# Will this change to a Trainium2 kernel pass its check?

The kernel runs 3 model parts in a row (loftr, wavlm, wan) on the 8 cores of one Trainium2 chip. It is written with Tile and Bass and kept as a source tree under src/, which a build step joins into one file. The check builds it, runs it in the instruction-level simulator with the race detector on, and compares the outputs with a reference. The source before the change passes.

## The change

~~~diff
--- a/src/common/exchange.py
+++ b/src/common/exchange.py
@@ -1,4 +1,3 @@
-from src.common.order import after
 from src.common.types import BF16, CORES
 GROUP = [list(range(CORES))]
 class Exchange:
@@ -45,11 +44,9 @@
     k.nc.sync.dma_start(out=tile[:].rearrange("p r c -> p (r c)"), in_=k.live[name + "_hbm"][:, :])
 def by_token(rows, tiles):
     return rows[:, :].rearrange("(t m) c -> m t c", t=tiles)
-def store(k, queue, out, rows, gate=""):
+def store(k, queue, out, rows):
     n = out.shape[1] // 2
     with k.tc.If(k.pids[queue] == 0):
         for at in (slice(0, n), slice(n, 2 * n)):
-            one = queue.dma_start(out=out[:, at], in_=rows[:, at])
-            if gate:
-                after(k.tc, one, k.exchange.arrived[gate], "the exchange has the DMA engines to itself")
+            queue.dma_start(out=out[:, at], in_=rows[:, at])
 
--- a/src/loftr/mlp.py
+++ b/src/loftr/mlp.py
@@ -59,7 +59,7 @@
     k.exchange.send(0, SLOTS, yT[:].rearrange("p k t -> p (k t)"))
     k.exchange.close()
 def send_output(k):
-    k.exchange.send(1, TILE_MAJOR_ROWS, k.live["loftr.y"][:], by_token(k.live["loftr.y_all"], TILES), sizes=dict(t=TILES, j=16))
+    k.exchange.send("loftr.y_all", TILE_MAJOR_ROWS, k.live["loftr.y"][:], by_token(k.live["loftr.y_all"], TILES), sizes=dict(t=TILES, j=16))
 def output(k):
-    store(k, k.nc.sync, k.outs[0][:, :], k.live["loftr.y_all"][:, :], gate="wavlm.y_all")
+    store(k, k.nc.sync, k.outs[0][:, :], k.live["loftr.y_all"][:, :])
 
--- a/src/loftr/plan.py
+++ b/src/loftr/plan.py
@@ -29,7 +29,7 @@
     Buf("loftr.h2T", (6, TOKENS), BF16, "loftr.up", "loftr.up"),
     Buf("loftr.zh", (6, TOKENS), F32, "loftr.up", "loftr.up", bufs=2),
     Buf("loftr.hid", (12, TOKENS), BF16, "loftr.up", "loftr.down"),
-    Buf("loftr.y", (D,), BF16, "loftr.down", "wavlm.out", rows=TOKENS),
+    Buf("loftr.y", (D,), BF16, "loftr.down", "wan.up", rows=TOKENS),
     Buf("loftr.yT", (6, 64), BF16, "loftr.down", "wavlm.attn"),
 ]
 EXCHANGES = {"loftr.mix": ("loftr.mix_in",), "loftr.y": ("wavlm.hT",)}
--- a/src/schedule.py
+++ b/src/schedule.py
@@ -30,7 +30,7 @@
     ),
     "loftr.out": (mlp.out_projection, fill(1)),
     "loftr.up": (tables(GELU), mlp.up),
-    "loftr.down": (mlp.down, tables(LOGS), opened("wavlm.mix"), mlp.send_output, turn_vectors, rope.tables, fill(1)),
+    "loftr.down": (mlp.down, tables(LOGS), opened("wavlm.mix"), turn_vectors, rope.tables, fill(1)),
     "wavlm.qkv": (
         load("wavlm.w_o", "wavlm.w_up", "wavlm.w_down", "wan.w_mod/a", "wan.w_ck"), wavlm_qkv.qkv,
     ),
@@ -78,11 +78,11 @@
     "wan.crossout": (wan_out.cross_out,),
     "wan.gather": (
         wan_out.gather_rows, close, fetched("wan.h2a", "wan.h2b"), load("wan.w_down"),
-        opened("wan.parts"), enter.send_output, tables(GELU),
+        opened("wan.parts"), mlp.send_output, enter.send_output, tables(GELU),
         mod.gate5, wan_mlp.bias_rows, fill(3.5),
     ),
     "wan.up": (wan_mlp.up, wan_mlp.residual),
-    "wan.down": (arrived("wavlm.y_all"), mlp.output, wavlm_mlp.output, wan_mlp.down),
+    "wan.down": (arrived("loftr.y_all"), arrived("wavlm.y_all"), mlp.output, wavlm_mlp.output, wan_mlp.down),
     "wan.reduce": (wan_mlp.reduce,),
     "wan.end": (wan_mlp.output,),
 }
--- a/src/wan/plan.py
+++ b/src/wan/plan.py
@@ -107,7 +107,7 @@
     "wan.stats": ("wan.stat_k_all", "wan.cstat_all", "wan.stat_q_all"),
     "wan.mix": ("wan.mod/b", "wan.cv_hbm", "wan.ck_hbm", "wan.mix_all"),
     "wan.h2": ("wan.h2a_hbm", "wan.h2b_hbm"),
-    "wan.parts": ("wavlm.y_all", *(f"wan.parts_{tile}" for tile in range(4)), "wan.y_01", "wan.y_2", "wan.y_3"),
+    "wan.parts": ("loftr.y_all", "wavlm.y_all", *(f"wan.parts_{tile}" for tile in range(4)), "wan.y_01", "wan.y_2", "wan.y_3"),
 }
 SHARED = {
     **{f"wan.{name}_hbm": (128, 8 * 6 * TOKENS) for name in ("h2a", "h2b")}, "wan.ck_hbm": (128, 8 * 512), "wan.cv_hbm": (128, 8 * 512),
--- a/src/wavlm/plan.py
+++ b/src/wavlm/plan.py
@@ -35,7 +35,7 @@
     Buf("wavlm.y", (HALF,), BF16, "wavlm.reduce", "wan.up"),
 ]
 EXCHANGES = {
-    "wavlm.mix": ("wavlm.mix_all", "loftr.y_all"),
+    "wavlm.mix": ("wavlm.mix_all",),
     "wavlm.h2": ("wavlm.h2T",),
     "wavlm.parts": ("wan.mod/a", "wavlm.parts"),
 }
~~~

## Review

The diff renames the exchange slot of loftr.y_all from 1 to a name, moves its send to wan.gather and drops the gate in store. This read of src/common/exchange.py, the first file of the diff, asks how send and close count their semaphores and slots, and what a string as first argument of send means.

~~~text
$ cat -n src/common/exchange.py | sed -n '1,55p'
1	from src.common.order import after
2	from src.common.types import BF16, CORES
3	GROUP = [list(range(CORES))]
4	class Exchange:
5	    def __init__(self, k, buffers, shared):
6	        self.k, self.buffers, self.shared = k, buffers, shared
7	        self.arrived = {}
8	        self.sent = {}
9	        self.open_name = None
10	    def open(self, name, stream=None):
11	        k = self.k
12	        for b in self.buffers[name]:
13	            k.live[b] = self._in_hbm(b) if b in self.shared else k.sbuf(b)
14	        outs = [self._all(b) for b in self.buffers[name]]
15	        self.open_name, self.block = name, k.tc.collective(replica_groups=GROUP, shared_outs=outs, sems=len(outs), stream=stream)
16	        self.cc = self.block.__enter__()
17	        self.incs = {b: (sem, 0) for b, sem in zip(self.buffers[name], self.cc.sems)}
18	    def _in_hbm(self, name):
19	        return self.k.nc.dram_tensor(name.replace(".", "_"), list(self.shared[name]), BF16, addr_space="Shared")
20	    def _all(self, name):
21	        return self.k.live[name][:, :] if name in self.shared else self.k.live[name][:]
22	    def send(self, buf, form, src, dst=None, **more):
23	        name = self.buffers[self.open_name][buf] if isinstance(buf, int) else buf
24	        dst, (sem, inc) = self.k.live[name][:] if dst is None else dst, self.incs[name]
25	        self.incs[name] = sem, inc + self.cc.remote_dma_broadcast_einops(dst, src, remote_sem=sem, **form, **more)
26	        self.sent[self.open_name] = self.sent[name] = self.cc.last_trigger
27	    def wait(self, *names):
28	        for name in names:
29	            wait = self.cc.wait_inc(*self.incs.pop(name), acquire=[self._all(name)])
30	            self.arrived.setdefault(self.open_name, wait)
31	            self.arrived[name] = wait
32	    def close(self):
33	        self.wait(*self.incs)
34	        self.block.__exit__(None, None, None)
35	        self.open_name = None
36	SLOTS = dict(repeat="R p c -> S p R c")
37	ROWS = dict(repeat="R (j t) c -> S (R j) t c")
38	TILE_MAJOR_ROWS = dict(repeat="R (t j) c -> S (R j) t c")
39	SWAP_COLUMNS = dict(rearrange="R p S c -> S p R c")
40	SWAP_ROWS = dict(rearrange="R (S j) t c -> S (R j) t c")
41	def gather(k, name, src):
42	    k.exchange.send(name + "_hbm", SLOTS, src, k.live[name + "_hbm"][:, :].rearrange("p (r c) -> p r c", r=CORES))
43	def fetch(k, name):
44	    k.live[name] = tile = k.sbuf(name)
45	    k.nc.sync.dma_start(out=tile[:].rearrange("p r c -> p (r c)"), in_=k.live[name + "_hbm"][:, :])
46	def by_token(rows, tiles):
47	    return rows[:, :].rearrange("(t m) c -> m t c", t=tiles)
48	def store(k, queue, out, rows, gate=""):
49	    n = out.shape[1] // 2
50	    with k.tc.If(k.pids[queue] == 0):
51	        for at in (slice(0, n), slice(n, 2 * n)):
52	            one = queue.dma_start(out=out[:, at], in_=rows[:, at])
53	            if gate:
54	                after(k.tc, one, k.exchange.arrived[gate], "the exchange has the DMA engines to itself")
~~~

The lines show that open allocates each listed buffer, in HBM if it is in shared, otherwise by k.sbuf, and gives one semaphore per buffer; send looks a string up in incs. Following the buffers and exchanges that the diff touches, this grep asks where loftr.y, loftr.y_all, wavlm.y_all, wan.parts and wavlm.mix are placed, sent and waited for.

~~~text
$ grep -rnE 'y_all|loftr\.y"|wavlm\.y"|"wan\.parts|wan\.y_|"wavlm\.mix|send_output|mlp\.output|"wan\.out"|wavlm\.out' src
src/wan/mlp.py:75:                k.exchange.send(f"wan.parts_{tile}", SWAP, t[f"wan.part_{tile}"][:], sizes=dict(j=16))
src/wan/mlp.py:78:        k.exchange.wait(f"wan.parts_{tile}")
src/wan/mlp.py:81:                part = t[f"wan.parts_{tile}"][:, HALF * h + 384 * c : HALF * h + 384 * c + 384]
src/wan/mlp.py:84:        name = "wan.y_01" if tile < 2 else f"wan.y_{tile}"
src/wan/mlp.py:99:    k.exchange.wait("wan.y_01")
src/wan/mlp.py:104:    for name, lo in (("wan.y_01", 0), ("wan.y_2", 256)):
src/wan/mlp.py:108:        queue.dma_start(out=k.outs[2][384:512, at], in_=k.live["wan.y_3"][:, at])
src/wan/plan.py:15:    *quarters("o", D, *[("wan.x", "wan.out")] * 2, *[("wan.qk", "wan.out")] * 2),
src/wan/plan.py:35:    Buf("wan.gate2", (HALF,), F32, "wan.gates", "wan.out"),
src/wan/plan.py:75:    Buf("wan.mix_all", (16, TOKENS), BF16, "wan.qk", "wan.out"),
src/wan/plan.py:79:    Buf("wan.x2", (HALF,), F32, "wan.out", "wan.crossout"),
src/wan/plan.py:80:    Buf("wan.x2b", (HALF,), BF16, "wan.out", "wan.queries"),
src/wan/plan.py:96:    *(Buf(f"wan.parts_{tile}", (D,), BF16, "wan.gather", "wan.reduce") for tile in range(4)),
src/wan/plan.py:102:    Buf("wan.y_3", (D,), BF16, "wan.gather", "wan.end"),
src/wan/plan.py:110:    "wan.parts": ("wavlm.y_all", *(f"wan.parts_{tile}" for tile in range(4)), "wan.y_01", "wan.y_2", "wan.y_3"),
src/wan/plan.py:114:    "wan.y_01": (256, D), "wan.y_2": (128, D),
src/wan/enter.py:8:    y, xn, x = t["wavlm.y"], k.sbuf("wan.xn"), k.sbuf("wan.x")
src/wan/enter.py:17:def send_output(k):
src/wan/enter.py:20:        rows = by_token(t["wavlm.y_all"], 4)[:, :, 384 * h : 384 * h + 384]
src/wan/enter.py:21:        k.exchange.send("wavlm.y_all", ROWS, t["wavlm.y"][p, :], rows, sizes=dict(t=4, j=16), exact_deps=True)
src/wan/enter.py:26:            k.nc.sync.dma_start(out=res[to, 384 * h : 384 * h + 384], in_=k.live["wavlm.y"][p, :])
src/wavlm/mlp.py:44:    t["wavlm.y"], gains = k.sbuf("wavlm.y"), t["wavlm.gains"]
src/wavlm/mlp.py:45:    halves.scale_rows(k, t["wavlm.y"][:], ps[:], mean, rstd, gains[:, 2, :], gains[:, 3, :], k.sbuf("wavlm.z2")[:])
src/wavlm/mlp.py:47:    store(k, k.nc.sync, k.outs[1][:, :], k.live["wavlm.y_all"][:, :])
src/wavlm/plan.py:8:    Buf("wavlm.w_o", (6, D), BF16, "loftr.qkv", "wavlm.out"),
src/wavlm/plan.py:22:    Buf("wavlm.mix", (8, TOKENS), BF16, "wavlm.attn", "wavlm.gather"),
src/wavlm/plan.py:23:    Buf("wavlm.mix_all", (8, TOKENS), BF16, "loftr.down", "wavlm.out"),
src/wavlm/plan.py:24:    Buf("wavlm.xn", (HALF,), BF16, "wavlm.out", "wavlm.gather"),
src/wavlm/plan.py:35:    Buf("wavlm.y", (HALF,), BF16, "wavlm.reduce", "wan.up"),
src/wavlm/plan.py:38:    "wavlm.mix": ("wavlm.mix_all", "loftr.y_all"),
src/wavlm/plan.py:42:SHARED = {"wavlm.y_all": (512, D)}
src/wavlm/attention.py:9:        self.k, self.mix, self.soft = k, k.sbuf("wavlm.mix"), Softmax(k, 1, "wavlm_soft")
src/wavlm/load.py:8:LOADS = [Load(f"wavlm.w_{name}", own=128) for name in "qkv"] + [Load("wavlm.w_o", gate="loftr.y"), Load("wavlm.w_up"), Load("wavlm.w_down")]
src/wavlm/out.py:10:    mix, w, rows, ps = t["wavlm.mix_all"], t["wavlm.w_o"], t["wavlm.rows"], k.psum([128, HALF])
src/wavlm/out.py:12:    halves.project(k, ps, [k.consts.order[0:80, :]], lambda _, h: t["loftr.y"][:, HALF * h : HALF * (h + 1)], stop=False)
src/schedule.py:29:        opened("loftr.y"), fill(1.4),
src/schedule.py:33:    "loftr.down": (mlp.down, tables(LOGS), opened("wavlm.mix"), mlp.send_output, turn_vectors, rope.tables, fill(1)),
src/schedule.py:38:        wavlm_attention.attend, batch("memory", "sync", wan_load.memory, gate="wavlm.mix"), load("wan.w_cv"),
src/schedule.py:41:    "wavlm.out": (wavlm_out.out_projection,),
src/schedule.py:75:    "wan.out": (wan_out.out_projection,),
(52 lines in all)
~~~

The grep gave wavlm.y_all in SHARED at src/wavlm/plan.py:42, a read of loftr.y at src/wavlm/out.py:12, and wan.y_01 waited for at src/wan/mlp.py:99; its list was cut, so the loftr placement was not shown. Following the new lifetime of loftr.y, this read of the loftr plan asks what its last stage, shared set and neighbours are.

~~~text
$ cat -n src/loftr/plan.py | sed -n '1,50p'
1	from src.common.arena import Buf
2	from src.common.types import BF16, F32, PART
3	from src.loftr.config import D, HIDDEN, TILES, TOKENS
4	BUFS = [
5	    *(Buf(f"loftr.w_{name}", (6, 128), BF16, "start", "loftr.attn") for name in "qkv"),
6	    Buf("loftr.w_o", (6, D), BF16, "start", "loftr.out"),
7	    Buf("loftr.w_mup:0", (3, HIDDEN), BF16, "start", "loftr.up"),
8	    Buf("loftr.w_mup:1", (3, HIDDEN), BF16, "start", "loftr.up"),
9	    Buf("loftr.w_mdown:0", (6, D), BF16, "loftr.attn", "loftr.down"),
10	    Buf("loftr.w_mdown:1", (6, D), BF16, "loftr.attn", "loftr.down"),
11	    Buf("loftr.rows", (D,), BF16, "start", "loftr.down"),
12	    Buf("loftr.causal", (128,), BF16, "start", "loftr.attn"),
13	    Buf("loftr.x_all", (D,), BF16, "start", "loftr.attn", bufs=TILES),
14	    Buf("loftr.x", (D,), BF16, "start", "loftr.out", rows=TOKENS),
15	    Buf("loftr.junk", (D,), BF16, "loftr.qkv", "loftr.qkv"),
16	    Buf("loftr.hT", (6, TILES * PART), BF16, "loftr.qkv", "loftr.attn"),
17	    Buf("loftr.e", (256,), F32, "loftr.qkv", "loftr.attn", bufs=4),
18	    Buf("loftr.qT", (TILES * PART,), BF16, "loftr.qkv", "loftr.attn"),
19	    Buf("loftr.kT", (TILES * PART,), BF16, "loftr.qkv", "loftr.attn"),
20	    Buf("loftr.v", (TILES, 2, 65), BF16, "start", "loftr.attn"),
21	    Buf("loftr.k_rows", (4, 128), BF16, "loftr.qkv", "loftr.attn"),
22	    Buf("loftr.s", (2, TILES, 128), BF16, "loftr.qkv", "loftr.attn"),
23	    Buf("loftr.state", (2, 65), BF16, "loftr.qkv", "loftr.attn", bufs=2),
24	    Buf("loftr.root", (256,), F32, "loftr.qkv", "loftr.attn", bufs=2),
25	    Buf("loftr.mix", (8, TOKENS), BF16, "loftr.attn", "loftr.up"),
26	    Buf("loftr.mix_in", (8, TOKENS), BF16, "start", "loftr.out"),
27	    Buf("loftr.x2", (D,), F32, "loftr.out", "loftr.down", rows=TOKENS),
28	    Buf("loftr.x2n", (D,), BF16, "loftr.out", "loftr.up", rows=TOKENS),
29	    Buf("loftr.h2T", (6, TOKENS), BF16, "loftr.up", "loftr.up"),
30	    Buf("loftr.zh", (6, TOKENS), F32, "loftr.up", "loftr.up", bufs=2),
31	    Buf("loftr.hid", (12, TOKENS), BF16, "loftr.up", "loftr.down"),
32	    Buf("loftr.y", (D,), BF16, "loftr.down", "wavlm.out", rows=TOKENS),
33	    Buf("loftr.yT", (6, 64), BF16, "loftr.down", "wavlm.attn"),
34	]
35	EXCHANGES = {"loftr.mix": ("loftr.mix_in",), "loftr.y": ("wavlm.hT",)}
36	SHARED = {"loftr.y_all": (TILES * PART, D)}
~~~

Following the Buf entry of loftr.y in the diff, whose last stage moves from wavlm.out to wan.up, this grep over src asks where Buf entries are turned into addresses and where gates on arrived or sent are looked up by name.

~~~text
$ grep -rnE 'class (Arena|Buf|Load)|Buf\b.*=|def (sbuf|place|release|free|opened|arrived|close|fetched|batch|load)\b|\.arrived|\.sent\b|last_trigger|loftr.y_all' src
src/wan/plan.py:25:    Buf("wan.twice", (4, 64, 2), BF16, "start", "loftr.down", bufs=2),
src/wan/plan.py:58:    Buf("wan.sq", (2, 512), BF16, "wan.qk", "wan.qk", bufs=2),
src/wan/plan.py:68:    Buf("wan.t1", (512,), BF16, "wan.qk", "wan.v", bufs=2),
src/wan/plan.py:69:    Buf("wan.t2", (512,), BF16, "wan.qk", "wan.v", bufs=2),
src/wan/plan.py:72:    Buf("wan.p", (1, 512), BF16, "wan.attn", "wan.attn", bufs=3),
src/wan/plan.py:73:    Buf("wan.pT", (4, 512), BF16, "wan.attn", "wan.attn", bufs=2),
src/wan/plan.py:83:    Buf("wan.junk", (384,), F32, "wan.queries", "wan.queries", bufs=2),
src/wan/plan.py:85:    Buf("wan.cp", (1, MEMORY), BF16, "wan.cross", "wan.cross", bufs=3),
src/wan/plan.py:86:    Buf("wan.cpT", (2, 128), BF16, "wan.cross", "wan.cross", bufs=2),
src/wan/plan.py:90:    Buf("wan.h2t", (3, 2, TOKENS), BF16, "wan.gather", "wan.gather", bufs=2),
src/wan/plan.py:94:    Buf("wan.hid", (512,), BF16, "wan.up", "wan.down", bufs=HTILES),
src/wan/plan.py:101:    Buf("wan.y", (HALF,), BF16, "wan.down", "wan.end", bufs=4),
src/wavlm/plan.py:12:    Buf("wavlm.gain_rows", (D,), BF16, "start", "wavlm.attn", rows=4),
src/wavlm/plan.py:20:    Buf("wavlm.p", (1, 256), BF16, "wavlm.attn", "wavlm.attn", bufs=4),
src/wavlm/plan.py:21:    Buf("wavlm.pT", (2, 2, 128), BF16, "wavlm.attn", "wavlm.attn", bufs=4),
src/wavlm/plan.py:31:    Buf("wavlm.hid", (512,), BF16, "wavlm.mlp", "wavlm.mlp", bufs=3),
src/wavlm/plan.py:38:    "wavlm.mix": ("wavlm.mix_all", "loftr.y_all"),
src/common/arena.py:8:class Buf:
src/common/arena.py:24:def place(bufs):
src/common/arena.py:44:class Arena:
src/common/arena.py:51:    def sbuf(self, name, rows=None):
src/common/stream.py:9:class Load:
src/common/stream.py:29:            after(k.tc, section, k.exchange.sent[gate], "the exchange has the DMA engines to itself")
src/common/stream.py:57:            after(k.tc, section, k.exchange.sent[load.gate], "the exchange has the DMA engines to itself")
src/common/steps.py:2:def load(*names):
src/common/steps.py:4:def opened(name, stream=None):
src/common/steps.py:10:def batch(name, queue, *adders, gate=""):
src/common/steps.py:19:def close(k):
src/common/steps.py:21:def arrived(name):
src/common/steps.py:23:def fetched(*names):
src/common/exchange.py:7:        self.arrived = {}
src/common/exchange.py:8:        self.sent = {}
src/common/exchange.py:26:        self.sent[self.open_name] = self.sent[name] = self.cc.last_trigger
src/common/exchange.py:30:            self.arrived.setdefault(self.open_name, wait)
src/common/exchange.py:31:            self.arrived[name] = wait
src/common/exchange.py:32:    def close(self):
src/common/exchange.py:54:                after(k.tc, one, k.exchange.arrived[gate], "the exchange has the DMA engines to itself")
src/common/kernel.py:37:    def batch(self, queue, name):
src/loftr/mlp.py:62:    k.exchange.send(1, TILE_MAJOR_ROWS, k.live["loftr.y"][:], by_token(k.live["loftr.y_all"], TILES), sizes=dict(t=TILES, j=16))
src/loftr/mlp.py:64:    store(k, k.nc.sync, k.outs[0][:, :], k.live["loftr.y_all"][:, :], gate="wavlm.y_all")
(52 lines in all)
~~~

The loftr plan showed loftr.y_all in SHARED at line 36 and loftr.y still ending at wavlm.out at line 32; the grep pointed to place at src/common/arena.py:24. The hazards are shared SBUF bytes or overflow from the longer loftr.y, the lost store gate, the semaphore count and the queue order. This read asks how place assigns addresses and stages.

~~~text
$ cat -n src/common/arena.py | sed -n '1,80p'
1	import re
2	from dataclasses import dataclass
3	from src.common.stages import at
4	from src.common.types import F32, PART
5	SBUF_BYTES = 209_000
6	BANK = 2048
7	@dataclass(frozen=True)
8	class Buf:
9	    name: str
10	    shape: tuple
11	    dtype: object
12	    first: str
13	    last: str
14	    bufs: int = 1
15	    rows: int = PART
16	    @property
17	    def bytes(self):
18	        n = 4 if self.dtype == F32 else 2
19	        for d in self.shape:
20	            n *= d
21	        return -(-n // 32) * 32
22	    def meets(self, other):
23	        return at(self.first) <= at(other.last) and at(other.first) <= at(self.last)
24	def place(bufs):
25	    placed = []
26	    for b in sorted(bufs, key=lambda b: (-b.bytes * b.bufs, b.name)):
27	        size, low = b.bytes * b.bufs, 0
28	        for start, end, _ in sorted((s, e, o.name) for s, e, o in placed if b.meets(o)):
29	            if start - low >= size:
30	                break
31	            low = max(low, end)
32	        placed.append((low, low + size, b))
33	    top = max(e for _, e, _ in placed)
34	    assert top <= SBUF_BYTES, f"the plan needs {top} bytes of a partition"
35	    return {b.name: s for s, _, b in placed}, top
36	class Live(dict):
37	    def __init__(self, bufs):
38	        super().__init__()
39	        self.bufs, self.stage = bufs, "start"
40	    def __getitem__(self, name):
41	        b = self.bufs.get(name)
42	        assert b is None or at(b.first) <= at(self.stage) <= at(b.last), f"{name} in {self.stage}: planned for {b.first} ... {b.last}"
43	        return super().__getitem__(name)
44	class Arena:
45	    def __init__(self, tc, pool, psum, bufs):
46	        self.tc, self.pool, self.banks = tc, pool, psum
47	        self.bufs = {b.name: b for b in bufs}
48	        assert len(self.bufs) == len(bufs), "two buffers of one name"
49	        self.offsets, self.top = place(bufs)
50	        self.live = Live(self.bufs)
51	    def sbuf(self, name, rows=None):
52	        b = self.bufs[name]
53	        assert at(b.first) <= at(self.live.stage) <= at(b.last), f"{name} taken in {self.live.stage}: planned for {b.first} ... {b.last}"
54	        shape = [rows or b.rows, *b.shape]
55	        return self.pool.tile(shape, b.dtype, name=re.sub(r"\W", "_", name), tag=name, bufs=b.bufs, offset=self.offsets[name])
56	    def psum(self, shape, dtype=F32, kind="one"):
57	        return self.banks.tile(shape, dtype, name="ps_" + kind, tag=kind, **KINDS[kind])
58	KINDS = {
59	    "one": dict(offset=0, bufs=7), "five": dict(offset=0, bufs=5), "sums": dict(offset=5 * BANK, bufs=2),
60	    "warm": dict(offset=7 * BANK, bufs=1),
61	}
~~~

That read also leaves open the order of stages and of sends inside wan.parts. Following mlp.send_output, the stage entry wan.gather and arrived in the diff, this read of src/schedule.py asks what runs before the moved send and wait.

~~~text
$ cat -n src/schedule.py | sed -n '1,80p'
1	from concourse import mybir
2	from src.common import consts, vectors, warm
3	from src.common.kernel import Kernel
4	from src.common.stages import STAGES
5	from src.common.steps import arrived, batch, close, fetched, fill, ident, load, opened, other_tables, step, tables, turn_vectors, vectors_of
6	from src.loftr import attention, load as loftr_load, mlp, plan as loftr_plan
7	from src.wan import attention as wan_attention, cross, enter, fold, load as wan_load, memory, mlp as wan_mlp, mod
8	from src.wan import out as wan_out, plan as wan_plan, qkv as wan_qkv, rope
9	from src.wavlm import attention as wavlm_attention, load as wavlm_load, mlp as wavlm_mlp, out as wavlm_out
10	from src.wavlm import plan as wavlm_plan, qkv as wavlm_qkv
11	PLAN = [*consts.BUFS, *warm.BUFS, *vectors.BUFS, *loftr_plan.BUFS, *wavlm_plan.BUFS, *wan_plan.BUFS]
12	LOADS = [*loftr_load.LOADS, *wavlm_load.LOADS, *wan_load.LOADS]
13	EXCHANGES = {**loftr_plan.EXCHANGES, **wavlm_plan.EXCHANGES, **wan_plan.EXCHANGES}
14	SHARED = {**loftr_plan.SHARED, **wavlm_plan.SHARED, **wan_plan.SHARED}
15	ORDERED = {getattr(mybir.EngineType, e) for e in ("SP", "PE", "DVE", "Activation", "Pool")}
16	LOGS, EXPS, GELU = "natural_log_exp_and_others", "exp_and_others", "gelu_apprx_tanh_and_others"
17	WORK = {
18	    "start": (
19	        loftr_load.tokens, tables(LOGS), batch("first", "scalar", ident, vectors_of("first"), loftr_load.small),
20	        load("loftr.w_k"), batch("own", "sync", vectors_of("own"), loftr_load.own), load("loftr.w_q", "loftr.w_v", "loftr.w_o"),
21	        batch("rows", "sync", loftr_load.rows), load("loftr.w_mup:0", "loftr.w_mup:1"),
22	        batch("later", "sync", vectors_of("later"), wavlm_load.small, wan_load.small),
23	        opened("loftr.mix"), fill(2.8),
24	    ),
25	    "loftr.qkv": (attention.heads,),
26	    "loftr.attn": (
27	        attention.attend, load("loftr.w_mdown:0", "loftr.w_mdown:1", "wavlm.w_q", "wavlm.w_k", "wavlm.w_v"),
28	        batch("tables", "sync", other_tables, wan_load.angles, wavlm_load.positions),
29	        opened("loftr.y"), fill(1.4),
30	    ),
31	    "loftr.out": (mlp.out_projection, fill(1)),
32	    "loftr.up": (tables(GELU), mlp.up),
33	    "loftr.down": (mlp.down, tables(LOGS), opened("wavlm.mix"), mlp.send_output, turn_vectors, rope.tables, fill(1)),
34	    "wavlm.qkv": (
35	        load("wavlm.w_o", "wavlm.w_up", "wavlm.w_down", "wan.w_mod/a", "wan.w_ck"), wavlm_qkv.qkv,
36	    ),
37	    "wavlm.attn": (
38	        wavlm_attention.attend, batch("memory", "sync", wan_load.memory, gate="wavlm.mix"), load("wan.w_cv"),
39	        opened("wavlm.h2"), wavlm_load.gains, fill(1),
40	    ),
41	    "wavlm.out": (wavlm_out.out_projection,),
42	    "wavlm.gather": (
43	        wavlm_out.gather_rows, close, load("wan.w_k", "wan.w_q", "wan.w_mod:0/b"), opened("wavlm.parts"),
44	        tables(EXPS), mod.silu, memory.columns, wavlm_out.residual_rows, step(mod.modulation, "a"),
45	        step(mod.send, "a"), memory.values, tables(GELU), fill(1.5),
46	    ),
47	    "wavlm.mlp": (wavlm_mlp.mlp, close, opened("wan.x"), tables(LOGS)),
48	    "wan.mod": (load("wan.w_v", "wan.w_mod:1/b"), memory.keys, fill(1.4)),
49	    "wan.memory": (),
50	    "wavlm.reduce": (step(wavlm_mlp.reduce, fold.gain_and_bias), step(fold.scaled, "k")),
51	    "wavlm.end": (),
52	    "wan.x": (enter.enter, load("wan.w_o|0", "wan.w_o|1"), opened("wan.stats")),
53	    "wan.values": (
54	        step(fold.weights, "k"), step(fold.weights, "q"), fold.column_biases, step(mod.modulation, "b"), step(fold.weights, "v"), fold.row_bias,
55	        fill(2.4),
56	    ),
57	    "wan.qk": (
58	        wan_qkv.rows_copy, step(wan_qkv.project, "k", 0), step(wan_qkv.project, "k", 1), step(wan_qkv.stats, "k"), step(rope.turn, "k", 0),
59	        step(rope.send_stats, "stat_k", "cstat"),
60	        step(wan_qkv.project, "q", 0), step(rope.turn, "k", 1), step(wan_qkv.project, "q", 1), step(wan_qkv.stats, "q"), step(rope.turn, "q", 0),
61	        step(rope.send_stats, "stat_q"), close, opened("wan.mix"), step(mod.send, "b"),
62	        load("wan.w_o|2", "wan.w_o|3", "wan.w_cq|0", "wan.w_cq|2"), enter.residual,
63	    ),
64	    "wan.v": (
65	        step(rope.turn, "q", 1), step(wan_qkv.values, (0, 1, 2)), rope.key_scale, memory.key_roots, step(rope.scale_key, 0),
66	        step(rope.scale_key, 1),
67	    ),
68	    "wan.rope": (rope.query_scale,),
69	    "wan.attn": (wan_attention.attend,),
70	    "wan.gates": (
71	        close, load("wan.w_cq|1", "wan.w_cq|3"), memory.fetch,
72	        load("wan.w_co|0", "wan.w_co|2", "wan.w_co|1", "wan.w_co|3", "wan.w_up|0", "wan.w_up|2", "wan.w_up|1", "wan.w_up|3"),
73	        opened("wan.h2"), fill(3), mod.gate2, step(mod.gain, 4),
74	    ),
75	    "wan.out": (wan_out.out_projection,),
76	    "wan.queries": (cross.queries,),
77	    "wan.cross": (cross.cross,),
78	    "wan.crossout": (wan_out.cross_out,),
79	    "wan.gather": (
80	        wan_out.gather_rows, close, fetched("wan.h2a", "wan.h2b"), load("wan.w_down"),
~~~

The lines show that place packs Bufs greedily by size and lifetime and asserts a top of at most 209000 bytes, and that before the change loftr.y_all was sent in loftr.down (line 33); the diff moves this send to wan.gather. Whether the total fits is open. The diff raises the wan.parts semaphores from eight to nine. Following tc.collective and its sems at exchange.py:15, this grep asks where collective is defined and whether a limit on semaphores or sends is enforced.

~~~text
$ grep -rnE 'def (collective|remote_dma_broadcast_einops|wait_inc|last_trigger)|exact_deps|max_sems|sems: int|shared_outs' lib/concourse
(library or docs, not printed)
~~~

The grep pointed to lib/concourse/tile.py lines 692, 727 and 952 for the collective block, wait_inc and the send; it showed no sem limit by name. This read asks what wait_inc and the block guarantee about acquire, counts and exit, the first of which decides the store that lost its gate.

~~~text
$ cat -n lib/concourse/tile.py | sed -n '684,763p'
(library or docs, not printed)
~~~

The schedule hunk of the diff puts both outputs after two arrived steps and before wan_mlp.down in wan.down. Following wan.y_01 and the wait at src/wan/mlp.py:99 from the earlier grep, this read asks in what order wan.parts sends, waits, closes and stores, and whether a store on sync can stand ahead of work that its own wait needs.

~~~text
$ cat -n src/wan/mlp.py | sed -n '34,108p'
34	        nc.vector.tensor_tensor(tmp[p, :], t["wan.b_down"][p, :], gate[p, at], ALU.mult)
35	    nc.vector.tensor_tensor(x3[:], x3[:], tmp[:], ALU.add)
36	    t["wan.x3_high"], t["wan.x3_low"] = high, low = k.sbuf("wan.x3_high"), k.sbuf("wan.x3_low")
37	    halves.two_parts(k, high[:], low[:], x3[:])
38	def bias_rows(k):
39	    rows, row = k.live["wan.rows"], ROW_BIASES.index("b_down")
40	    k.live["wan.b_down"] = out = k.sbuf("wan.b_down")
41	    for c in range(2):
42	        ps = k.psum([128, 384])
43	        pick = row_pick(k, N_ROWS, row, TOKENS)
44	        halves.bias(k, ps, pick, lambda h: rows[0:N_ROWS, HALF * h + 384 * c : HALF * h + 384 * c + 384], stop=True)
45	        k.nc.vector.tensor_copy(out[:, 384 * c : 384 * c + 384], ps[:])
46	class Down:
47	    def __init__(self, k):
48	        self.k, self.sums = k, [k.psum([128, 384], kind="sums") for _ in range(2)]
49	        self.rings = [[k.psum([128, 512], kind="five") for _ in range(n)] for n in (3, 2)]
50	        self.n = 0
51	    def residual(self):
52	        for c, ps in enumerate(self.sums):
53	            for name in ("high", "low"):
54	                x = self.k.live["wan.x3_" + name][:, 384 * c : 384 * c + 384]
55	                self.k.nc.tensor.matmul(ps[:], self.k.consts.ident, x, start=name == "high", stop=True, skip_group_check=True)
56	    def parts(self, jobs):
57	        k, t = self.k, self.k.live
58	        hid, w, pipe = t["wan.hid"], t["wan.w_down"], Pipe(k, f"wan_down{self.n}", self.rings[self.n % 2])
59	        self.n += 1
60	        pipe.touch("pe", *hid, w)
61	        pipe.touch("dve", t["wan.gate5"])
62	        for tile, n in jobs:
63	            part = t.get(f"wan.part_{tile}")
64	            if part is None:
65	                t[f"wan.part_{tile}"] = part = k.sbuf(f"wan.part_{tile}")
66	            out, lo = part[:, 384 * n : 384 * n + 384], 384 * n
67	            pairs = [(hid[m][0:HTILE, tile::4], w[0:HTILE, m, lo : lo + 384]) for m in range(HTILES)]
68	            gate = t["wan.gate5"][:, lo : lo + 384]
69	            pipe.job([128, 384], pairs, "dve", lambda e, ps, out=out, gate=gate: e.tensor_tensor(out, ps, gate, ALU.mult))
70	            if n == 3 or (tile, n) == jobs[-1]:
71	                pipe.finished(part)
72	        pipe.run(late=3 if self.n == 1 else 0)
73	        for tile, n in jobs:
74	            if n == 3:
75	                k.exchange.send(f"wan.parts_{tile}", SWAP, t[f"wan.part_{tile}"][:], sizes=dict(j=16))
76	    def rows(self, tile):
77	        k, t, y = self.k, self.k.live, self.k.sbuf("wan.y")
78	        k.exchange.wait(f"wan.parts_{tile}")
79	        for c, ps in enumerate(self.sums):
80	            for h, p in halves.HALVES:
81	                part = t[f"wan.parts_{tile}"][:, HALF * h + 384 * c : HALF * h + 384 * c + 384]
82	                k.nc.tensor.matmul(ps[p, :], k.consts.fold_block(tile), part, start=False, stop=True, skip_group_check=True)
83	            copy(k.nc.vector if c and tile == 3 else k.nc.scalar, y[:, 384 * c : 384 * c + 384], ps[:])
84	        name = "wan.y_01" if tile < 2 else f"wan.y_{tile}"
85	        to = t[name][:] if tile == 3 else t[name][PART * tile : PART * tile + PART, :] if tile < 2 else t[name][:, :]
86	        k.exchange.send(name, dict(repeat="R (h j) c -> S (R j) (h c)"), y[tile::4, :], to, sizes=dict(h=2))
87	def down(k):
88	    d = Down(k)
89	    jobs = [(tile, n) for tile in range(4) for n in range(4)]
90	    d.residual()
91	    d.parts(jobs[0:10])
92	    d.rows(0)
93	    d.parts(jobs[10:14])
94	    d.rows(1)
95	    d.parts(jobs[14:16])
96	    d.rows(2)
97	    k.live["wan.down"] = d
98	def reduce(k):
99	    k.exchange.wait("wan.y_01")
100	    k.warm.fill(2000)
101	    k.live["wan.down"].rows(3)
102	    k.exchange.close()
103	def output(k):
104	    for name, lo in (("wan.y_01", 0), ("wan.y_2", 256)):
105	        rows = k.live[name].shape[0]
106	        store(k, k.nc.sync, k.outs[2][lo : lo + rows, :], k.live[name][:, :])
107	    for queue, at in ((k.nc.sync, slice(0, HALF)), (k.nc.scalar, slice(HALF, D))):
108	        queue.dma_start(out=k.outs[2][384:512, at], in_=k.live["wan.y_3"][:, at])
~~~

The same grep gave wavlm.y sent at src/wan/enter.py:21 with exact_deps, and the moved loftr.y is sent without it just before. This read asks what enter.send_output reads, whether its two halves share a semaphore with the loftr send, and which form each uses.

~~~text
$ cat -n src/wan/enter.py | sed -n '1,30p'
1	from src.common import halves
2	from src.common.exchange import ROWS, SLOTS, by_token
3	from src.common.norm import normalize
4	from src.wan.config import EPS
5	from src.wan.fold import scaled
6	def enter(k):
7	    nc, t = k.nc, k.live
8	    y, xn, x = t["wavlm.y"], k.sbuf("wan.xn"), k.sbuf("wan.x")
9	    mean, rstd = halves.stats(k, [y[:]], EPS, "wan_ln")
10	    for name in "qv":
11	        scaled(k, name)
12	    normalize(k, xn[:], y[:], mean, rstd)
13	    ps = halves.turn(k, xn, 3)
14	    nc.vector.tensor_copy(x[:], ps[:])
15	    k.exchange.send(0, SLOTS, x[:].rearrange("p j c -> p (j c)"))
16	    k.exchange.close()
17	def send_output(k):
18	    t = k.live
19	    for h, p in halves.HALVES:
20	        rows = by_token(t["wavlm.y_all"], 4)[:, :, 384 * h : 384 * h + 384]
21	        k.exchange.send("wavlm.y_all", ROWS, t["wavlm.y"][p, :], rows, sizes=dict(t=4, j=16), exact_deps=True)
22	def residual(k):
23	    k.live["wan.res"] = res = k.sbuf("wan.res")
24	    for _, to in halves.HALVES:
25	        for h, p in halves.HALVES:
26	            k.nc.sync.dma_start(out=res[to, 384 * h : 384 * h + 384], in_=k.live["wavlm.y"][p, :])
~~~

These lines closed three things: wan.parts sends go by name, reduce waits for wan.y_01 by name at mlp.py:99, and wan.end stores come after close. The SBUF fit of a longer loftr.y is open. Following Buf and place to the wan Bufs that loftr.y now meets, this read asks how large they are and in which stages the plan is fullest.

~~~text
$ cat -n src/wan/plan.py | sed -n '1,80p'
1	from src.common.arena import Buf
2	from src.common.types import BF16, F32
3	from src.wan.config import D, HALF, HEADS, HIDDEN, HTILES, MEMORY, TILES, TOKENS
4	def quarters(name, width, *first_and_last):
5	    return [Buf(f"wan.w_{name}|{q}", (3, width), BF16, first, last) for q, (first, last) in enumerate(first_and_last)]
6	WEIGHTS = [
7	    Buf("wan.w_mod:0/b", (6, 768), BF16, "wavlm.gather", "wan.values"),
8	    Buf("wan.w_mod:1/b", (6, 768), BF16, "wan.mod", "wan.values"),
9	    Buf("wan.w_mod/a", (TILES, 384), BF16, "wavlm.qkv", "wavlm.gather"),
10	    Buf("wan.w_ck", (TILES, 256), BF16, "wavlm.qkv", "wan.mod"),
11	    Buf("wan.w_cv", (TILES, 256), BF16, "wavlm.attn", "wavlm.gather"),
12	    Buf("wan.w_k", (TILES, 256), BF16, "wavlm.gather", "wan.values"),
13	    Buf("wan.w_q", (TILES, 256), BF16, "wavlm.gather", "wan.values"),
14	    Buf("wan.w_v", (TILES, 256), BF16, "wan.mod", "wan.v"),
15	    *quarters("o", D, *[("wan.x", "wan.out")] * 2, *[("wan.qk", "wan.out")] * 2),
16	    *quarters("cq", D, *[("wan.qk", "wan.queries"), ("wan.gates", "wan.queries")] * 2),
17	    *quarters("co", D, *[("wan.gates", "wan.crossout")] * 4),
18	    *quarters("up", HIDDEN, *[("wan.gates", "wan.up")] * 4),
19	    Buf("wan.w_down", (HTILES, D), BF16, "wan.gather", "wan.down"),
20	]
21	EARLY = [
22	    Buf("wan.rows", (D,), BF16, "start", "wan.reduce"),
23	    Buf("wan.cos_in", (4, 64), BF16, "start", "loftr.down"),
24	    Buf("wan.sin_in", (4, 64), BF16, "start", "loftr.down"),
25	    Buf("wan.twice", (4, 64, 2), BF16, "start", "loftr.down", bufs=2),
26	    Buf("wan.cosT", (512,), BF16, "loftr.qkv", "wan.rope"),
27	    Buf("wan.sinT", (512,), BF16, "loftr.qkv", "wan.rope"),
28	    Buf("wan.mem", (2, D), BF16, "wavlm.attn", "wavlm.gather"),
29	    Buf("wan.memT", (TILES, MEMORY), BF16, "wavlm.gather", "wan.mod"),
30	    Buf("wan.silu", (TILES,), BF16, "wavlm.attn", "wan.attn"),
31	    Buf("wan.mod_own/b", (6,), F32, "wan.values", "wan.queries"),
32	    Buf("wan.mod/b", (48,), F32, "wan.qk", "wan.reduce"),
33	    Buf("wan.mod_own/a", (3,), F32, "wavlm.attn", "wan.mod"),
34	    Buf("wan.mod/a", (24,), F32, "wavlm.attn", "wan.reduce"),
35	    Buf("wan.gate2", (HALF,), F32, "wan.gates", "wan.out"),
36	    Buf("wan.gate5", (D,), F32, "wan.gather", "wan.down"),
37	    Buf("wan.ck", (2, MEMORY), BF16, "wavlm.gather", "wan.crossout"),
38	    Buf("wan.cv", (2, 256), BF16, "wavlm.gather", "wan.crossout"),
39	    Buf("wan.csq", (2, MEMORY), BF16, "wavlm.gather", "wan.values"),
40	    Buf("wan.cstat", (MEMORY,), F32, "wavlm.gather", "wan.attn"),
41	    Buf("wan.cstat_all", (MEMORY,), F32, "wavlm.mlp", "wan.attn"),
42	    Buf("wan.crk", (MEMORY,), F32, "wan.v", "wan.attn"),
43	    Buf("wan.ck_all", (HEADS, MEMORY), BF16, "wan.gates", "wan.cross"),
44	    Buf("wan.cv_all", (HEADS // 2, 2, 256), BF16, "wan.gates", "wan.cross"),
45	]
46	SELF = [
47	    Buf("wan.w_qf", (6, 256), BF16, "wavlm.mlp", "wan.qk"),
48	    Buf("wan.w_kf", (6, 256), BF16, "wavlm.mlp", "wan.qk"),
49	    Buf("wan.w_vf", (6, 256), BF16, "wavlm.mlp", "wan.attn"),
50	    *(Buf("wan.fold_" + name, (6, 256), F32, "wavlm.reduce", "wan.values") for name in "kqv"),
51	    Buf("wan.fold_b", (8,), F32, "wan.x", "wan.qk"),
52	    Buf("wan.fold_row", (256,), BF16, "wan.mod", "wan.attn"),
53	    Buf("wan.b_v", (256,), BF16, "start", "wan.values"),
54	    Buf("wan.xn", (384,), BF16, "wan.x", "wan.x"),
55	    Buf("wan.x", (3, 128), BF16, "wan.x", "wan.v"),
56	    Buf("wan.xT", (8, 6 * TOKENS), BF16, "wavlm.mlp", "wan.v"),
57	    Buf("wan.xTv", (6, 512), BF16, "wan.qk", "wan.attn"),
58	    Buf("wan.sq", (2, 512), BF16, "wan.qk", "wan.qk", bufs=2),
59	    Buf("wan.qg", (2, 512), BF16, "wan.qk", "wan.v"),
60	    Buf("wan.kg", (2, 512), BF16, "wan.qk", "wan.v"),
61	    Buf("wan.v", (4, 256), BF16, "wan.v", "wan.attn"),
62	    Buf("wan.stat_q", (512,), F32, "wan.qk", "wan.attn"),
63	    Buf("wan.stat_k", (512,), F32, "wan.qk", "wan.attn"),
64	    Buf("wan.stat_q_all", (512,), F32, "wan.x", "wan.rope"),
65	    Buf("wan.stat_k_all", (512,), F32, "wan.x", "wan.rope"),
66	    Buf("wan.rk", (512,), F32, "wan.v", "wan.v"),
67	    Buf("wan.rq", (4,), F32, "wan.rope", "wan.attn"),
68	    Buf("wan.t1", (512,), BF16, "wan.qk", "wan.v", bufs=2),
69	    Buf("wan.t2", (512,), BF16, "wan.qk", "wan.v", bufs=2),
70	    Buf("wan.qT", (2, 512), BF16, "wan.qk", "wan.attn"),
71	    Buf("wan.kT", (2, 512), BF16, "wan.qk", "wan.attn"),
72	    Buf("wan.p", (1, 512), BF16, "wan.attn", "wan.attn", bufs=3),
73	    Buf("wan.pT", (4, 512), BF16, "wan.attn", "wan.attn", bufs=2),
74	    Buf("wan.mix", (8, 2, TOKENS), BF16, "wan.attn", "wan.queries"),
75	    Buf("wan.mix_all", (16, TOKENS), BF16, "wan.qk", "wan.out"),
76	]
77	CROSS = [
78	    Buf("wan.res", (HALF,), BF16, "wan.qk", "wan.queries"),
79	    Buf("wan.x2", (HALF,), F32, "wan.out", "wan.crossout"),
80	    Buf("wan.x2b", (HALF,), BF16, "wan.out", "wan.queries"),
~~~

The read did not show the fullest stage: it gave lifetimes and shapes, with w_o, w_cq, w_co and w_up quarters all live in wan.gates, while D, HALF and HIDDEN stayed unprinted, so the fit stays open. The ninth semaphore of wan.parts, at exchange.py:15, is also open. Which limit on collective semaphores, if any, do the library lines state?

~~~text
$ grep -rnE 'COLLECTIVE_SEM|NUM_[A-Z_]*SEM|MAX_[A-Z_]*SEM|N_[A-Z_]*SEMS|collective_sem\w* *[=:(]|sems: int|n_sems *(<|>)|sems *(<=|>|<) |collective semaphores|semaphore slots' lib/concourse
(library or docs, not printed)
~~~

The last result gave a ring of collective semaphores, default 8, that grows to the largest count asked for up to NUM_COLLECTIVE_SEM_LANES, whose value was not shown. Nine therefore likely fits. The SBUF fit is not closed, since no byte total was printed and several Buf plans were not read. Does the check confirm that the changed kernel passes?

## Verdict

1. The change moves the loftr.y_all send from wavlm.mix to wan.parts, moves its wait to wan.down, drops the store gate and keeps loftr.y until wan.up.
2. Lost gate: exchange.py:54 ordered the store after the wavlm.y_all wait, with DMA contention as its stated reason. The data is guarded by wait_inc with acquire at exchange.py:29, which, for a buffer that the peers wrote, holds whatever this core reads or writes there afterwards until the arrivals are in (tile.py, wait_inc). The new arrived step precedes mlp.output in wan.down. Closed.
3. Counts: exchange.py:17 gives each buffer its own semaphore, and line 24 looks the name up. The sends at enter.py:21 and wan/mlp.py:75 and 86 use names, as does the wait at mlp.py:99, so the shifted indices touch none of these. Line 29 pops loftr.y_all, so close at mlp.py:102 does not wait for it twice. Closed.
4. Nine semaphores instead of eight: the ring grows above its default of 8 up to a lane limit that was not printed. Likely fits, still open.
5. SBUF: arena.py:22-33 keeps loftr.y apart from every Buf whose lifetime meets the new one, so no bytes are shared while it lives. Whether top stays under 209000 (line 34) was not computed; this risk weighs most, and loftr.y takes only D BF16 values of each partition it uses, so it likely fits. Open.
6. Order: loftr.y is ready long before wan.gather, and no line read makes its send depend on the later stores. A cycle is unlikely.

Forecast: passes.

## The check

~~~text
tile_stack_loftr_wavlm_wan.py: 47 modules, 2046 lines
Relative error of output 0 in the simulator: 3.005e-03
Relative error of output 1 in the simulator: 8.285e-03
Relative error of output 2 in the simulator: 7.940e-03
1 passed
~~~

## What the pass rests on

The check passed, with relative errors of 3.005e-03, 8.285e-03 and 7.940e-03, so the forecast held; the pass does not say which guard counted. The diff adds the arrived step for loftr.y_all to wan.down and drops the store gate. Following that step from the import at src/schedule.py:5, what exactly does arrived call, and does it do anything beside the wait?

~~~text
$ cat -n src/common/steps.py | sed -n '1,45p'
1	from src.common import exchange
2	def load(*names):
3	    return lambda k: k.stream.issue(*names)
4	def opened(name, stream=None):
5	    return lambda k: k.exchange.open(name, stream)
6	def fill(us):
7	    return lambda k: k.warm.fill(int(us * 1000))
8	def tables(set_name):
9	    return lambda k: k.nc.scalar.preload_act_table_set(set_name)
10	def batch(name, queue, *adders, gate=""):
11	    def issue(k):
12	        b = k.batch(getattr(k.nc, queue), name)
13	        for add in adders:
14	            add(k, b)
15	        b.issue(gate)
16	    return issue
17	def step(work, *args):
18	    return lambda k: work(k, *args)
19	def close(k):
20	    k.exchange.close()
21	def arrived(name):
22	    return lambda k: k.exchange.wait(name)
23	def fetched(*names):
24	    return lambda k: [exchange.fetch(k, name) for name in names]
25	def ident(k, b):
26	    k.consts.add_first(b)
27	def other_tables(k, b):
28	    k.consts.add_later(b)
29	def vectors_of(bank):
30	    return lambda k, b: k.vectors.add(bank, b)
31	def turn_vectors(k):
32	    k.vectors.turn("later")
~~~

The same pass leaves open where a read of shared HBM without the acquire would be caught. Following dram_tensor and addr_space at src/common/exchange.py:19, do the simulator's lines name a check on reads of unwritten memory, and a race check that covers remote writes?

~~~text
$ grep -rnE 'potentially conflicting with|uninitialized|RaceCondition|SemaphoreRace' lib/concourse/bass_interp.py
(library or docs, not printed)
~~~

Following the wan.gather and wan.down entries of the diff, what do the lines of src/schedule.py from wan.crossout to the end hold now, and what runs after the last stage?

~~~text
$ cat -n src/schedule.py | sed -n '76,130p'
76	    "wan.queries": (cross.queries,),
77	    "wan.cross": (cross.cross,),
78	    "wan.crossout": (wan_out.cross_out,),
79	    "wan.gather": (
80	        wan_out.gather_rows, close, fetched("wan.h2a", "wan.h2b"), load("wan.w_down"),
81	        opened("wan.parts"), mlp.send_output, enter.send_output, tables(GELU),
82	        mod.gate5, wan_mlp.bias_rows, fill(3.5),
83	    ),
84	    "wan.up": (wan_mlp.up, wan_mlp.residual),
85	    "wan.down": (arrived("loftr.y_all"), arrived("wavlm.y_all"), mlp.output, wavlm_mlp.output, wan_mlp.down),
86	    "wan.reduce": (wan_mlp.reduce,),
87	    "wan.end": (wan_mlp.output,),
88	}
89	def run(tc, ins, outs):
90	    with (
91	        tc.sbuf_pool(name="arena", bufs=1) as pool,
92	        tc.sbuf_pool(name="scratch", bufs=2) as scratch,
93	        tc.psum_pool(name="banks", bufs=1) as psum,
94	        tc.manual_schedule(engines=ORDERED),
95	    ):
96	        k = Kernel(tc, ins, outs, pool, psum, scratch, PLAN, LOADS, EXCHANGES, SHARED)
97	        for stage in STAGES:
98	            k.live.stage = stage
99	            with tc.nc.named_scope(stage):
100	                for work in WORK[stage]:
101	                    work(k)
~~~

The lines of steps.py showed that arrived calls exchange.wait on the name and does nothing else; the grep named RaceCondition in bass_interp.py but not how remote writes are checked; WORK in schedule.py ends with wan.end. This patch takes away the arrived step for loftr.y_all, leaving close to wait later. Does the check then report the store as a race?

The arrived step for loftr.y_all in wan.down announces the peers' increments with the buffer as acquire, which holds core 0's store to outs[0] until the rows of all peers have landed. Without it the name stays in incs until exchange.close in wan.reduce, which is traced after mlp.output. The store then reads shared HBM with nothing that orders it after the peers' remote writes, so the race detector should report a data race between these writes and the store.

~~~diff
--- a/src/schedule.py
+++ b/src/schedule.py
@@ -82,7 +82,7 @@
         mod.gate5, wan_mlp.bias_rows, fill(3.5),
     ),
     "wan.up": (wan_mlp.up, wan_mlp.residual),
-    "wan.down": (arrived("loftr.y_all"), arrived("wavlm.y_all"), mlp.output, wavlm_mlp.output, wan_mlp.down),
+    "wan.down": (arrived("wavlm.y_all"), mlp.output, wavlm_mlp.output, wan_mlp.down),
     "wan.reduce": (wan_mlp.reduce,),
     "wan.end": (wan_mlp.output,),
 }
~~~

The build should go through; the run on 8 cores then likely stops with a RaceCondition on loftr_y_all, between a peer's remote write and core 0's store to outs[0]. If the read comes early, an error for reading unwritten memory is the less likely message.

~~~text
tile_stack_loftr_wavlm_wan.py: 47 modules, 2046 lines
E   concourse.bass_interp.WorkerRaceCondition: Worker process crashed during simulation: 1 (exit code 1)
E   Worker 1 raised bass_rust.RaceCondition: Multi-core race on loftr_y_all: prior op issued by core 2, current op issued by core 0 (detected on core 0)
E   READ(loftr_y_all) without proper synchronization with prior op WRITE(loftr_y_all) that updates collective_0_88 to 36, but this READ only waited on collective_0_88 >= 32. The current op is SDMA packets on HWDGE queue of SP (qSPDynamicHW) engines 0,1,2,3,4,5,6,7,8,9,10,11,12,13,14,15 (#98 on engine 0).
E   Prior Instruction I-2615 :  PL RemoteDMABroadcastHostgenTriggerAnt wait:S[monotonic_255]>=R[Pool_monotonic_255_cnt] out=[dt.bfloat16@loftr_y_all_set:[[1, 1], [1, 491520]]] in=[dt.bfloat16@loftr_y_772_set:[[768, 80], [1, 768]]] contiguous_bytes=1536 remote_sem=113 remote_sem_name=collective_0_88 local_sem_update=SyncUpdate(sync_type='semaphore', id=141, ant_name='DMAHOSTGEN2_88', update_mode='sem-add-imm', update_value=16, update_reg=None) src_stride_d=0 src_stride_i=4194304 src_stride_j=262144 dst_stride_s=24576 dst_stride_i=196608 dst_stride_j=1536 dim_i=5 dim_j=16 dst_shared=True cce=0 cce_dtype=0 replica_group_size=8 port_peer_only=False  layer=timed_kernel/wan.gather
E   Current Instruction I-2781 :  SP DMACopy wait:S[DMAHW5_88]>=16 out=[dt.bfloat16@out_0_set:[[768, 640], [1, 384]]] in=[dt.bfloat16@loftr_y_all_set:[[768, 640], [1, 384]]] queue=qSPDynamicHW mode=Copy oob_is_err=True cce_op=AluOpType.bypass single_packet=False ant_dge_precooked=False  update:S[DMAHW5_88]+=16 layer=timed_kernel/wan.down
E   Prior WRITE AP: PhysicalAccessPattern(ap=[[98304, 5], [768, 16], [1, 768]], offset=24576, dtype=dt.bfloat16, dynamic_ap_info=None, memref='loftr_y_all', memsetref='loftr_y_all_set', shape_register=None, bass_ap=None)
E   Current READ AP: PhysicalAccessPattern(ap=[[768, 640], [1, 384]], offset=0, dtype=dt.bfloat16, dynamic_ap_info=None, memref='loftr_y_all', memsetref='loftr_y_all_set', shape_register=None, bass_ap=None)
E   Shadow view of prior WRITE:1981
E   Shadow view of current READ:2019
E   Prior Instruction Traceback:
E     File "test_sim_stack_loftr_wavlm_wan.py", line 1161, in test_tile_stack_loftr_wavlm_wan
E       _rtest()
E     File "test_sim_stack_loftr_wavlm_wan.py", line 867, in test_tile_stack_loftr_wavlm_wan
E       _ret = tile_stack_loftr_wavlm_wan_kernel(tc, ins, outs)
E     File "src/main.py:8, in tile_stack_loftr_wavlm_wan_kernel
E       schedule__run(tc, ins, outs)
E     File "src/schedule.py:101, in schedule__run
E       work(k)
E     File "src/loftr/mlp.py:62, in loftr_mlp__send_output
E       k.exchange.send("loftr.y_all", common_exchange__TILE_MAJOR_ROWS, k.live["loftr.y"][:], common_exchange__by_token(k.live["loftr.y_all"], loftr_config__TILES), sizes=dict(t=loftr_config__TILES, j=16))
E     File "src/common/exchange.py:24, in send
E       self.incs[name] = sem, inc + self.cc.remote_dma_broadcast_einops(dst, src, remote_sem=sem, **form, **more)
E     File "concourse/tile.py", line 989, in remote_dma_broadcast_einops
E     File "concourse/bass.py", line 830, in remote_dma_broadcast_einops
E   Current Instruction Traceback:
E     File "test_sim_stack_loftr_wavlm_wan.py", line 1161, in test_tile_stack_loftr_wavlm_wan
E       _rtest()
E     File "test_sim_stack_loftr_wavlm_wan.py", line 867, in test_tile_stack_loftr_wavlm_wan
E       _ret = tile_stack_loftr_wavlm_wan_kernel(tc, ins, outs)
E     File "src/main.py:8, in tile_stack_loftr_wavlm_wan_kernel
E       schedule__run(tc, ins, outs)
E     File "src/schedule.py:101, in schedule__run
E       work(k)
E     File "src/loftr/mlp.py:64, in loftr_mlp__output
E       common_exchange__store(k, k.nc.sync, k.outs[0][:, :], k.live["loftr.y_all"][:, :])
E     File "src/common/exchange.py:51, in common_exchange__store
E       queue.dma_start(out=out[:, at], in_=rows[:, at])
E   caused by RuntimeError: in instruction I-2781: OpDebugInfo(OpDebugInfoData { op_name: None, tensorizer_id: None, filename: Some("tile_stack_loftr_wavlm_wan.py"), lineno: Some(226), bass_funcname: Some("common_exchange__store"), kernel_name: Some("test_tile_stack_loftr_wavlm_wan:timed_kernel/wan.down"), 
1 failed
~~~

## Why

The store in `src/loftr/mlp.py` reads `loftr.y_all` on the SP queue. In `wan.down` of `src/schedule.py`, `arrived("loftr.y_all")` is traced before `mlp.output`, and `wait` in `src/common/exchange.py` names that buffer in `acquire`. The `wait_inc` docstring in `lib/concourse/tile.py` says that whatever a core reads or writes afterwards in an acquired buffer written by its peers is held until the arrivals. With that step removed, the run ended in a RaceCondition: core 0's READ had waited only for `collective_0_88` >= 32, while core 2's WRITE from `send_output` updates it to 36. The changed kernel passed without the old gate. The runs do not isolate the longer lifetime of `loftr.y` or the ninth semaphore of `wan.parts`.

In these runs, the store of `loftr.y_all` held where the wait acquiring that buffer was traced before it, and raced where that wait was left to a close traced after it.

Read before the verdict: src/common/exchange.py:1-55, src/loftr/plan.py:1-50, src/common/arena.py:1-80, src/schedule.py:1-80, lib/concourse/tile.py:684-763, src/wan/mlp.py:34-108, src/wan/enter.py:1-30, src/wan/plan.py:1-80.
